# Will this change to a Trainium2 kernel pass its check?

The kernel runs 3 model parts in a row (opt, t5dec, granited) on the 8 cores of one Trainium2 chip. It is written with Tile and Bass and kept as a source tree under src/, which a build step joins into one file. The check builds it, runs it in the instruction-level simulator with the race detector on, and compares the outputs with a reference. The source before the change passes.

## The change

~~~diff
--- a/src/common/planner.py
+++ b/src/common/planner.py
@@ -30,11 +30,11 @@
         steps = []
         for n, load in enumerate(loads):
             time = 2 * prod(load.moves[0][1].shape) / (290e3 if window else 240e3)
-            hold = [self._milestone(window[0] + (window[1] - window[0]) * n / len(loads))] if window else []
+            hold = [self.milestone(window[0] + (window[1] - window[0]) * n / len(loads))] if window else []
             emit = lambda load=load: stream.single(load)
             steps.append(self.load(f"{name}.{n}", time, [*after, *hold], emit, "slow" if window else "lane"))
         return steps
-    def _milestone(self, work):
+    def milestone(self, work):
         done = 0.0
         for op in self.ops:
             if op.eng == "PE" and op.name.split(".")[0] in self.gemms:
--- a/src/opt/config.py
+++ b/src/opt/config.py
@@ -8,6 +8,7 @@
 WARM_UP = 13
 WINDOWS = {("up", 0): (1, 17), ("down", 0): (20, 39), ("qkvo", 1): (48, 53), ("up", 1): (62, 95), ("down", 1): (95, 125)}
 PREFETCH = {("down", 0): (85, 125), ("qkvo", 1): (126, 150)}
+SMALL = 55
 ARRIVALS = 44
 LATE = 0.0
 def input_shard_spec():
--- a/src/opt/layer.py
+++ b/src/opt/layer.py
@@ -1,4 +1,4 @@
-from src.opt.config import CHUNKS, LAYERS, PREFETCH, WINDOWS
+from src.opt.config import CHUNKS, LAYERS, PREFETCH, SMALL, WINDOWS
 from src.opt.attention import attention, out_proj
 from src.opt.consts import load_vectors, setup_consts
 from src.opt.first_norm import prompt
@@ -42,7 +42,8 @@
     for c in range(CHUNKS):
         for n, arrived in enumerate(finish(s, c, *parts[c])):
             store(s, c, n, arrived)
-def prefetch(s, groups):
+def prefetch(s, groups, small):
+    s.plan.load("next", 0.5, [s.plan.milestone(SMALL)], small)
     for (weights, window), loads in zip(PREFETCH.items(), groups):
         s.plan.loads("next", s.stream, loads, s.users[weights], window)
 
--- a/src/schedule.py
+++ b/src/schedule.py
@@ -22,8 +22,7 @@
     opt_stages.begin(opt)
     with opt.block():
         opt_stages.add_steps(opt)
-        load_gains(t5dec)
-        opt_stages.prefetch(opt, t5dec.loads.early())
+        opt_stages.prefetch(opt, t5dec.loads.early(), lambda: load_gains(t5dec))
         opt.plan.trace(opt.stream)
 def run_t5dec(t5dec, handed, granited):
     t5dec_stages.begin(t5dec, handed)
~~~

## Review

The diff moves load_gains(t5dec) from a direct call in src/schedule.py into a planned load step named next, held by a milestone of SMALL = 55. Where is load_gains defined, who calls it, and which lines read the gains or the milestone?

~~~text
$ grep -rnE 'load_gains|gains|_milestone|milestone|def prefetch|\.early\(' src
src/schedule.py:12:from src.t5dec.input import load_gains
src/schedule.py:25:        load_gains(t5dec)
src/schedule.py:26:        opt_stages.prefetch(opt, t5dec.loads.early())
src/common/planner.py:33:            hold = [self._milestone(window[0] + (window[1] - window[0]) * n / len(loads))] if window else []
src/common/planner.py:37:    def _milestone(self, work):
src/t5dec/layer.py:9:    input_gain, input_norm, input_norm_row, input_transpose, own_gains, own_residual, take_x,
src/t5dec/layer.py:25:    own_gains(k)
src/t5dec/input.py:7:def load_gains(k):
src/t5dec/input.py:43:def own_gains(k):
src/t5dec/input.py:46:    gains = k.tile("gains", [P, 2, 2], F32)
src/t5dec/input.py:47:    k.dve.tensor_copy(gains[:].rearrange("p n c -> p c n"), ps[:])
src/t5dec/input.py:48:    k.gain_c, k.gain_m = gains[:, 0, :], gains[:, 1, :]
src/opt/layer.py:45:def prefetch(s, groups):
src/granited/layer.py:5:from src.granited.consts import halve_gains, make_consts
src/granited/layer.py:30:            halve_gains(k)
src/granited/consts.py:31:    k.gains = tile("gains", [128, 2, LAYERS, 2], BF16)
src/granited/consts.py:34:        load(k.gains[:, which], src.rearrange("l (q t) -> q l t", t=2))
src/granited/consts.py:41:    k.half_gains = k.constant("half_gains", [128, 2, LAYERS, 2], F32)
src/granited/consts.py:47:def halve_gains(k):
src/granited/consts.py:48:    k.nc.vector.tensor_scalar(k.half_gains[:], k.gains[:], 0.5, None, op0=ALU.mult)
src/granited/residual.py:22:            self._gain(k.gains, self.sent).unsqueeze(2).to_broadcast([128, 2, B]),
src/granited/residual.py:35:        half = self._gain(k.half_gains, self.sent)
~~~

The grep put load_gains at src/t5dec/input.py line 7, its one call at src/schedule.py line 25, and own_gains at input.py line 43. Which tiles does load_gains fill, on which queue does it load, and which engine reads them?

~~~text
$ cat -n src/t5dec/input.py | sed -n '1,60p'
1	import concourse.bass as bass
2	from src.common.handover import interleaved
3	from src.common.matmul import turn
4	from src.common.names import ACTF, ALU, BF16, D, F32, KT, OWN, P
5	from src.common.norms import fast_root
6	from src.t5dec.config import EPS, SCALE, T
7	def load_gains(k):
8	    own = bass.ds(k.rank(k.sp) * OWN, OWN)
9	    k.stream.load(k.g_a_rows[:], k.ins["g_a"][:].rearrange("(h f) -> h f", h=2))
10	    for n, name in enumerate(("g_c", "g_m")):
11	        k.stream.load(k.own_gain_rows[n : n + 1, :], k.ins[name][own].unsqueeze(0))
12	def take_x(k, handed):
13	    k.handed = handed
14	    k.x_own = k.tile("x_own", [P, OWN], BF16)
15	    k.dve.tensor_copy(k.x_own[:], handed.own(k.rank(k.dve)))
16	def input_norm(k):
17	    junk = k.stage_tile("junk", [P, D], BF16)
18	    ssq, tmp = k.tile("ssq_a", [P, 2], F32), k.tile("tmp_a", [P, 4], F32)
19	    for h in range(2):
20	        half = slice(1024 * h, 1024 * h + 1024)
21	        k.act.activation(junk[:, half], k.handed.rows[:, half], ACTF.Square, accum_out=ssq[:, h : h + 1])
22	    total = k.tile("ssq_at", [P, 1], F32)
23	    k.dve.tensor_tensor(out=total[:], in0=ssq[:, 0:1], in1=ssq[:, 1:2], op=ALU.add)
24	    k.r_a = mean_root(k, total, tmp, "r_a")
25	    k.sc_a = k.tile("sc_a", [P, 1], F32)
26	    k.dve.tensor_scalar(out=k.sc_a[:], in0=k.r_a[:], scalar1=SCALE, scalar2=None, op0=ALU.mult)
27	def mean_root(k, total, tmp, name):
28	    out = k.tile(name, [P, 1], F32)
29	    k.dve.tensor_scalar(out=total[:], in0=total[:], scalar1=1.0 / D, scalar2=EPS, op0=ALU.mult, op1=ALU.add)
30	    fast_root(k.nc, out[:], total[:], tmp[:])
31	    return out
32	def input_norm_row(k):
33	    ps = k.bank("chain", [P, T], number=3)
34	    k.pe.matmul(ps[:], k.r_a[:].to_broadcast([P, P]), k.const.ident_f[:], start=True, stop=True)
35	    k.r_at = k.tile("r_at", [P, T], F32)
36	    k.dve.tensor_copy(k.r_at[:], ps[:])
37	def input_gain(k):
38	    ps = k.bank("chain", [P, 8, 2], BF16, 2)
39	    turn(k.nc, ps, [k.g_a_rows[:, OWN * u + c : OWN * u + OWN : 2] for u in range(4) for c in range(2)], k.const.ident)
40	    k.g_a = k.tile("g_a", [P, KT], F32)
41	    by_pair = "p (u b c) -> p u c b"
42	    k.dve.tensor_copy(k.g_a[:].rearrange(by_pair, u=4, b=2), ps[:].rearrange("p (u c) b -> p u c b", u=4))
43	def own_gains(k):
44	    ps = k.bank("chain", [P, 2, 2], BF16, 3)
45	    turn(k.nc, ps, interleaved(k.own_gain_rows), k.const.ident)
46	    gains = k.tile("gains", [P, 2, 2], F32)
47	    k.dve.tensor_copy(gains[:].rearrange("p n c -> p c n"), ps[:])
48	    k.gain_c, k.gain_m = gains[:, 0, :], gains[:, 1, :]
49	def input_transpose(k):
50	    k.h_t = k.stage_tile("h_t", [P, KT, T], BF16)
51	    for half in range(2):
52	        ps, tiles = k.bank("turn", [P, 8, P], BF16, half), slice(8 * half, 8 * half + 8)
53	        turn(k.nc, ps, [k.handed.tile(8 * half + j) for j in range(8)], k.const.ident)
54	        gain = k.g_a[:, tiles].unsqueeze(2).to_broadcast([P, 8, T])
55	        k.dve.tensor_tensor(out=k.h_t[:, tiles, :], in0=ps[:], in1=gain, op=ALU.mult)
56	def own_residual(k):
57	    ps = k.bank("chain", [P, 2, P], BF16, 3)
58	    turn(k.nc, ps, interleaved(k.x_own), k.const.ident)
59	    k.x_res = k.tile("x_res", [P, 2, T], F32)
60	    k.act.copy(k.x_res[:], ps[:])
~~~

The grep put the two calls that the src/schedule.py hunk changes in lines 25 and 26. In what order do begin, add_steps, load_gains, prefetch and trace run there, and what follows the block before t5dec uses the loaded gains?

~~~text
$ cat -n src/schedule.py | sed -n '1,60p'
1	from contextlib import ExitStack
2	from src.common.layer import Program
3	from src.common.order import settle
4	from src.granited import layer as granited_stages
5	from src.granited.config import B
6	from src.granited.consts import load_consts
7	from src.granited.plan import Granited
8	from src.opt import layer as opt_stages
9	from src.opt.plan import Opt
10	from src.t5dec import layer as t5dec_stages
11	from src.t5dec.ffn import send_output
12	from src.t5dec.input import load_gains
13	from src.t5dec.plan import T5dec
14	def run(tc, ins, outs):
15	    with ExitStack() as stack, tc.manual_schedule():
16	        program = Program(tc, stack.enter_context)
17	        opt, t5dec, granited = (make(program, ins[n], outs[n]) for n, make in enumerate((Opt, T5dec, Granited)))
18	        run_opt(opt, t5dec)
19	        rows = run_t5dec(t5dec, opt.handed, granited)
20	        run_granited(granited, rows)
21	def run_opt(opt, t5dec):
22	    opt_stages.begin(opt)
23	    with opt.block():
24	        opt_stages.add_steps(opt)
25	        load_gains(t5dec)
26	        opt_stages.prefetch(opt, t5dec.loads.early())
27	        opt.plan.trace(opt.stream)
28	def run_t5dec(t5dec, handed, granited):
29	    t5dec_stages.begin(t5dec, handed)
30	    with t5dec.block():
31	        t5dec.stream.until("t5dec.w_co")
32	        t5dec_stages.self_attention(t5dec)
33	        t5dec_stages.cross_attention(t5dec)
34	        load_consts(granited)
35	        granited.stream.until((0, "gu7"))
36	        t5dec_stages.feed_forward(t5dec)
37	        return send_output(t5dec, B)
38	def run_granited(granited, rows):
39	    granited_stages.begin(granited)
40	    with granited.block():
41	        granited_stages.take_x(granited, rows)
42	        x = granited_stages.decode(granited)
43	        settle(granited.tc, [*granited.stream.sections, *granited.ex.arrivals])
44	        granited_stages.finish(granited, x)
~~~

The grep put the milestone method at src/common/planner.py line 37 and its one caller at line 33. How does the planner place a load step, and what does the hold order?

~~~text
$ cat -n src/common/planner.py | sed -n '1,75p'
1	from math import prod
2	from src.common.order import behind
3	class Op:
4	    def __init__(self, name, eng, dur, deps, emit, lat, acquire, release, rank):
5	        self.name, self.eng, self.dur, self.emit = name, eng, dur, emit
6	        self.deps, self.lat = deps, lat
7	        self.acquire, self.release, self.rank = acquire, release, rank
8	        self.tail = 0.0
9	        self.start = self.end = self.traced = None
10	        self.hold = None
11	        self.alone = False
12	class Plan:
13	    HOPS = {("PE", "PE"): 0.2, ("PE", "*"): 0.15, ("*", "PE"): 0.12, ("*", "POOL"): 0.15}
14	    SLOW_LOADS = 3
15	    LOAD_SLACK = 20.0
16	    def __init__(self, slots, rank_of, gemms):
17	        self.ops, self.rank_of, self.gemms = [], rank_of, gemms
18	        slots = {**slots, "lane": 8, "slow": self.SLOW_LOADS}
19	        self.slots = {pool: [0.0] * n for pool, n in slots.items()}
20	        self.taken = dict.fromkeys(slots, 0)
21	    def add(self, name, eng, dur, deps=(), emit=None, lat=0.0, acquire=(), release=(), rank=0.0):
22	        rank += self.rank_of(name)
23	        op = Op(name, eng, dur, [d for d in deps if d is not None], emit, lat, acquire, release, rank)
24	        self.ops.append(op)
25	        return op
26	    def load(self, name, time, after, emit, lane="lane"):
27	        issue = self.add("W" + name, "SP", 0.47, after, emit, acquire=(lane,))
28	        return self.add("M" + name, "DMA", time, [issue], lat=2.0, release=[(issue, lane)])
29	    def loads(self, name, stream, loads, after=(), window=None):
30	        steps = []
31	        for n, load in enumerate(loads):
32	            time = 2 * prod(load.moves[0][1].shape) / (290e3 if window else 240e3)
33	            hold = [self._milestone(window[0] + (window[1] - window[0]) * n / len(loads))] if window else []
34	            emit = lambda load=load: stream.single(load)
35	            steps.append(self.load(f"{name}.{n}", time, [*after, *hold], emit, "slow" if window else "lane"))
36	        return steps
37	    def _milestone(self, work):
38	        done = 0.0
39	        for op in self.ops:
40	            if op.eng == "PE" and op.name.split(".")[0] in self.gemms:
41	                done += op.dur
42	                if done >= work:
43	                    return op
44	        raise AssertionError("the window lies ahead of the steps added so far")
45	    def named(self, name):
46	        return next(op for op in self.ops if op.name == name)
47	    def _hop(self, a, b):
48	        if a.eng == b.eng:
49	            return 0.0 if a.eng == "PE" else 0.04
50	        for key in ((a.eng, b.eng), (a.eng, "*"), ("*", b.eng)):
51	            if key in self.HOPS:
52	                return self.HOPS[key]
53	        return 0.08
54	    def _tails(self):
55	        for op in reversed(self.ops):
56	            op.tail += op.dur + op.lat
57	            for dep in op.deps:
58	                dep.tail = max(dep.tail, op.tail + self._hop(dep, op))
59	    def order(self, window=0.03):
60	        self._tails()
61	        users = {op: [] for op in self.ops}
62	        missing = {}
63	        for op in self.ops:
64	            missing[op] = len(op.deps)
65	            for dep in op.deps:
66	                users[dep].append(op)
67	        free, held = {}, {}
68	        ready = {op: 0.0 for op in self.ops if not missing[op]}
69	        placed = []
70	        def slot_time(op):
71	            slots = [(self.slots[a], self.taken[a]) for a in op.acquire]
72	            return max((times[n % len(times)] for times, n in slots), default=0.0)
73	        while ready:
74	            best = {}
75	            for op, at in ready.items():
~~~

planner.py lines 26 to 28 showed the load as an SP step with emit, holding a lane slot, and lines 37 to 44 returned a PE step as hold. Lines 59 to 75 only began the ordering. When does trace run emit, and what does it do with dependencies that are held?

~~~text
$ cat -n src/common/planner.py | sed -n '75,135p'
75	            for op, at in ready.items():
76	                start = max(at, free.get(op.eng, 0.0), slot_time(op))
77	                best.setdefault(op.eng, []).append((start, op))
78	            pick = None
79	            for cands in best.values():
80	                first = min(s for s, _ in cands)
81	                if first == float("inf"):
82	                    continue
83	                start, op = max(((s, o) for s, o in cands if s <= first + window), key=lambda c: c[1].tail + c[1].rank)
84	                if pick is None or start < pick[0]:
85	                    pick = (start, op)
86	            assert pick is not None, "the plan waits for a slot that nothing frees"
87	            start, op = pick
88	            op.start, op.end = start, start + op.dur
89	            free[op.eng] = op.end
90	            del ready[op]
91	            placed.append(op)
92	            for a in op.acquire:
93	                k = self.taken[a] % len(self.slots[a])
94	                self.taken[a] += 1
95	                self.slots[a][k] = float("inf")
96	                held[op, a] = k
97	            for taker, a in op.release:
98	                self.slots[a][held[taker, a]] = op.end + op.lat + 0.1
99	            for user in users[op]:
100	                missing[user] -= 1
101	                if not missing[user]:
102	                    ready[user] = max(d.end + d.lat + self._hop(d, user) for d in user.deps)
103	        assert len(placed) == len(self.ops), "the plan has a cycle"
104	        return placed
105	    def trace(self, stream):
106	        gemms, slow, sends = [], [], []
107	        for op in self.order():
108	            if op.acquire == ("slow",):
109	                held = [g for g in gemms[-30:] if g.end <= op.start - self.LOAD_SLACK][-1:]
110	                held += sends[-1:] + slow[-self.SLOW_LOADS :][: len(slow) >= self.SLOW_LOADS]
111	                stream.pace(*(before.traced for before in held))
112	                slow.append(op)
113	            if op.emit is not None:
114	                op.traced = op.emit()
115	            if op.eng == "PE" and op.traced is not None:
116	                gemms.append(op)
117	            if op.hold is not None:
118	                behind(stream.tc, op.traced, op.hold.traced, reason="leave the DMA engines to others")
119	            if op.alone:
120	                sends.append(op)
~~~

src/t5dec/input.py lines 8 to 11 showed load_gains filling g_a_rows and own_gain_rows through k.stream.load, with k.rank(k.sp) choosing the source of own_gain_rows. Where are these tiles placed, and where are rank, stream and the arena that holds them set?

~~~text
$ grep -rnE 'g_a_rows|own_gain_rows|def rank|\.rank\(|Stream\(|class Stream|def early|Arena|class .*Loads|def behind|def settle' src
src/common/layer.py:1:from src.common.arena import UNIT, Arena
src/common/layer.py:10:        self.arena, self.stream, self.ex, self.pipeline = Arena(tc, enter), Stream(tc), Exchange(tc), Pipeline(tc)
src/common/layer.py:13:    def rank(self, engine):
src/common/arena.py:49:class Arena:
src/common/stream.py:14:class Stream:
src/common/order.py:2:def behind(tc, instruction, *earlier, reason):
src/common/order.py:13:def settle(tc, instructions):
src/common/routes.py:11:def rank_of(arm):
src/t5dec/plan.py:23:        self.g_a_rows = vectors.tile("t5dec.g_a_rows", [2, 1024], BF16)
src/t5dec/plan.py:24:        self.own_gain_rows = vectors.tile("t5dec.own_gain_rows", [2, W], BF16)
src/t5dec/loads.py:12:class Loads:
src/t5dec/loads.py:38:    def early(self):
src/t5dec/input.py:8:    own = bass.ds(k.rank(k.sp) * OWN, OWN)
src/t5dec/input.py:9:    k.stream.load(k.g_a_rows[:], k.ins["g_a"][:].rearrange("(h f) -> h f", h=2))
src/t5dec/input.py:11:        k.stream.load(k.own_gain_rows[n : n + 1, :], k.ins[name][own].unsqueeze(0))
src/t5dec/input.py:15:    k.dve.tensor_copy(k.x_own[:], handed.own(k.rank(k.dve)))
src/t5dec/input.py:39:    turn(k.nc, ps, [k.g_a_rows[:, OWN * u + c : OWN * u + OWN : 2] for u in range(4) for c in range(2)], k.const.ident)
src/t5dec/input.py:45:    turn(k.nc, ps, interleaved(k.own_gain_rows), k.const.ident)
src/opt/plan.py:58:        self.own_column = self.pool.snap(first_column(BY_PARITY, self.rank(self.pool)))
src/opt/plan.py:59:        self.q = self.dve.snap(self.rank(self.dve) // 2)
src/opt/ranks.py:47:def rank_of(name):
src/opt/loads.py:16:        b = sync.snap(s.rank(sync) % 2)
src/granited/layer.py:16:    k.act.copy(k.x_own[:], handed.own(k.rank(k.act)))
src/granited/consts.py:32:    own = k.ins["g_a"][:, bass.ds(k.rank(k.sp) * OWN, OWN)]
~~~

The planner lines showed that trace runs the emit of each step that has one in order() order and calls stream.pace for slow steps; a lane step gets no pace of its own there. src/common/stream.py line 14 holds the Stream class. What do single and until issue, on which queue and semaphores, and what orders those loads?

~~~text
$ cat -n src/common/stream.py | sed -n '1,80p'
1	from dataclasses import dataclass, field
2	from itertools import cycle
3	from typing import Callable
4	from src.common.order import behind
5	@dataclass
6	class Load:
7	    key: object
8	    place: Callable
9	    moves: list
10	    lanes: int = 8
11	    holds: dict = field(default_factory=dict)
12	def whole(tile):
13	    return tile[:]
14	class Stream:
15	    LANES, SETS = 8, 2
16	    def __init__(self, tc):
17	        self.tc, self.sp = tc, tc.nc.sync
18	        self.sets = [[tc.alloc_semaphore(f"load{s}_{n}") for n in range(self.LANES)] for s in range(self.SETS)]
19	        self.turns = cycle(self.sets[0])
20	        self.marks = tc.alloc_semaphore("marks")
21	        self.marked, self.number = 0, {}
22	        self.fed = tc.alloc_semaphore("fed")
23	        self.queue, self.tiles, self.sections = [], {}, []
24	        self.held, self.held_at, self.newest = 0, {}, 0
25	    def add(self, loads):
26	        self.queue += loads
27	    def expect(self, *names):
28	        self.number |= {name: len(self.number) + n + 1 for n, name in enumerate(names)}
29	    def mark(self, name):
30	        self.marked += 1
31	        assert self.number[name] == self.marked, f"{name} is out of turn"
32	        assert self.marked > self.newest, f"{name} needs a load that waits for it"
33	        self.tc.nc.vector.nop().then_inc(self.marks, 1)
34	    def until(self, key):
35	        loads = []
36	        while not loads or loads[-1].key != key:
37	            loads.append(self.queue.pop(0))
38	        self.section(loads)
39	    def section(self, loads):
40	        self.sets.append(ring := self.sets.pop(0))
41	        pieces, count, done = [], [0] * self.LANES, {}
42	        for load in loads:
43	            tile = self.tiles[load.key] = load.place()
44	            for n, (cut, src) in enumerate(load.moves):
45	                lane = len(pieces) % load.lanes
46	                hold, pause = load.holds.get(n, (None, 0))
47	                self.held = max(self.held, self.number[hold] if hold else 0)
48	                pieces.append((ring[lane], count[lane], hold, pause, cut(tile), src))
49	                count[lane] += 16
50	                done.setdefault((ring[lane], count[lane]), []).append(tile)
51	            self.held_at[load.key] = self.held
52	        with self.tc.tile_critical(name=f"loads{len(self.sections)}", done=done) as section:
53	            for sem, before, hold, pause, out, src in pieces:
54	                if hold:
55	                    self.sp.wait_ge(self.marks, self.number[hold])
56	                if pause:
57	                    self.sp.nop(cycle_cnt=int(1200 * pause))
58	                if before:
59	                    self.sp.wait_ge(sem, before)
60	                self.sp.dma_start(out=out, in_=src).then_inc(sem, 16)
61	        self.sections.append(section.name)
62	    def __getitem__(self, key):
63	        self.newest = max(self.newest, self.held_at[key])
64	        return self.tiles[key]
65	    def feed(self, moves, engine, use, finish, tiles):
66	        self.sets.append(ring := self.sets.pop(0))
67	        with self.tc.tile_critical(done={(sem, 16): [] for sem in ring[: len(moves)]} | {(self.fed, 1): tiles}):
68	            for sem, (out, src) in zip(ring, moves):
69	                self.sp.dma_start(out=out, in_=src).then_inc(sem, 16)
70	            for n, sem in enumerate(ring[: len(moves)]):
71	                engine.wait_ge(sem, 16)
72	                use(n)
73	            engine.drain()
74	            finish().then_inc(self.fed, 1)
75	    def single(self, load):
76	        [(cut, src)], sem = load.moves, next(self.turns)
77	        tile, self.held_at[load.key] = load.place(), 0
78	        self.tiles[load.key] = tile
79	        with self.tc.tile_critical(name=f"loads{len(self.sections)}", done={(sem, 16): [tile]}) as section:
80	            self.sp.dma_start(out=cut(tile), in_=src).then_inc(sem, 16)
~~~

The grep put the tiles g_a_rows and own_gain_rows at src/t5dec/plan.py lines 23 and 24, in an object named vectors. Where is vectors opened, and when do T5dec loads and tiles get built?

~~~text
$ cat -n src/t5dec/plan.py | sed -n '1,60p'
1	from src.common.arena import KIB
2	from src.common.exchange import Landings
3	from src.common.layer import Layer
4	from src.common.names import BF16, F32, KT, N_CORES, P, U16
5	from src.t5dec import config
6	from src.t5dec.config import CH, FT, S, T, TH, W
7	from src.t5dec.loads import MARKS, Loads
8	EARLY = {
9	    "junk": 4, "s_self": 8, "p_self": 10, "pt_self": 11, "h_t": 12,
10	    **{f"prob{h}": 2 * h for h in range(4)}, **{f"prob_t{h}": 8 + 2 * h for h in range(4)}, "x2_gain": 12,
11	    **{f"gu{i}": i for i in range(5)}, **{f"act{i}": 8 + i / 2 for i in range(4)},
12	}
13	class T5dec(Layer):
14	    ARRIVALS = config.ARRIVALS
15	    def __init__(self, program, ins, out):
16	        super().__init__(program, "t5dec", ins, out)
17	        self.loads = Loads(self)
18	        self.early = self.area("early")
19	        self.units, self.sq = {}, []
20	        self.stream.expect(*MARKS)
21	        self.stream.add(self.loads.late())
22	        vectors = self.area("vectors")
23	        self.g_a_rows = vectors.tile("t5dec.g_a_rows", [2, 1024], BF16)
24	        self.own_gain_rows = vectors.tile("t5dec.own_gain_rows", [2, W], BF16)
25	    def place_tiles(self):
26	        tile = self.tile
27	        self.landings = Landings(self)
28	        landing = self.landings.place
29	        self.mix_g = landing("mix_g", [P, N_CORES, 2 * T])
30	        self.x2_land = landing("x2_g", [P, N_CORES, 2 * T + 4], U16)
31	        self.x2_g = self.x2_land[:].bitcast(BF16)
32	        self.cmix_a = [landing(f"cmix_a{h}", [P, N_CORES, TH]) for h in range(2)]
33	        self.cmix_b = landing("cmix_b", [P, N_CORES, 2 * TH])
34	        self.kt = tile("kt", [P, 2, S], BF16)
35	        self.y_g = landing("y_g", [P, N_CORES, W])
36	        self.v = tile("v", [P, CH, W], BF16)
37	        self.x3_land = landing("x3_g", [P, 2, N_CORES, 2 * TH + 4], U16)
38	        self.x3_g = self.x3_land[:].bitcast(BF16)
39	        self.hid_g = [landing(f"hid_g{i}", [P, N_CORES, T]) for i in range(FT)]
40	        self.mem_t = self.area("mem_t").tile("t5dec.mem_t", [P, CH, KT, P], BF16)
41	        self.qk_t = tile("qk_t", [P, 4, T], BF16)
42	        self.x2, self.x3 = (tile(name, [P, 2, T], F32) for name in ("x2", "x3"))
43	    def stage_tile(self, name, shape, dtype):
44	        return self.early.at(int(EARLY[name] * KIB), f"t5dec.{name}", shape, dtype)
45	    def weight(self, name):
46	        return self.stream[f"t5dec.{name}"]
47	    def by_parity(self, name, j):
48	        slot, c = divmod(j, 2)
49	        return self.weight(f"{name}{slot % 2}")[:, slot // 2 * 2 + c, :]
50	    def fill(self, tokens):
51	        for token in tokens.split():
52	            self.units.pop(token)()
53	def feature_tiles(x):
54	    return x.rearrange("t (h q s) -> t h s q", h=2, s=8)
~~~

The grep put class Arena at src/common/arena.py line 49, imported with UNIT by src/common/layer.py line 1. Which address ranges does the arena hand out, and which live ranges overlap the place where the T5dec gain tiles are likely set?

~~~text
$ cat -n src/common/arena.py | sed -n '1,80p'
1	from math import prod
2	from concourse import mybir
3	from src.common.names import F32, PSUM
4	KIB = 1024
5	BANK = 2048
6	UNIT = 32
7	DMA_UNIT = 256
8	TOP = 212_608
9	AREAS = {
10	    "program": {"const": (0, 4)},
11	    "opt": {
12	        "w2": (4, 36), "w3": (36, 68), "w0": (68, 100), "w1": (100, 132),
13	        "state": (132, 204),
14	    },
15	    "t5dec": {
16	        "weights": (4, 100),
17	        "mem_t": (100, 132), "early": (132, 148), "state": (148, 202.6875), "vectors": (204, TOP / KIB),
18	    },
19	    "granited": {
20	        "weights": (4, 156),
21	        "state": (156, 200.5), "consts": (202.6875, TOP / KIB),
22	        "first_x": (200.5, 202.6875), "gate": (200.5, 202.6875),
23	    },
24	}
25	BANKS = {
26	    "opt": {"acc": (0, 5), "s": (5, 2), "t": (7, 1)},
27	    "t5dec": {"turn": (0, 2), "fill": (2, 2), "chain": (4, 4)},
28	    "granited": {"chain": (0, 4), "keys": (4, 4)},
29	}
30	def size_of(shape, dtype):
31	    return prod(shape[1:]) * mybir.dt.size(dtype)
32	class Area:
33	    def __init__(self, arena, name, start, end):
34	        self.arena, self.name, self.start, self.next, self.end = arena, name, start, start, end
35	    def take(self, size, align=UNIT):
36	        first = -(-self.next // align) * align
37	        self.next = first + -(-size // UNIT) * UNIT
38	        assert self.next <= self.end, f"area {self.name} is {self.next - self.end} bytes too small"
39	        return first
40	    def tile(self, name, shape, dtype, align=UNIT):
41	        return self.arena.place(name, shape, dtype, self.take(size_of(shape, dtype), align))
42	    def at(self, offset, name, shape, dtype):
43	        assert self.start + offset + size_of(shape, dtype) <= self.end, f"{name} reaches beyond {self.name}"
44	        return self.arena.place(name, shape, dtype, self.start + offset)
45	    def ring(self, name, shape, dtype, turns, align=UNIT):
46	        size = -(-size_of(shape, dtype) // align) * align
47	        first = self.take(size * turns, align)
48	        return lambda: self.arena.place(name, shape, dtype, first, turns)
49	class Arena:
50	    def __init__(self, tc, enter):
51	        self.sbuf = enter(tc.sbuf_pool(name="arena", bufs=1))
52	        self.psum = enter(tc.tile_pool(name="banks", bufs=1, space=PSUM))
53	        self.count = 0
54	    def area(self, layer, name):
55	        return Area(self, f"{layer}.{name}", *(int(kib * KIB) for kib in AREAS[layer][name]))
56	    def place(self, name, shape, dtype, offset, turns=1):
57	        self.count += 1
58	        align = DMA_UNIT if offset % DMA_UNIT == 0 else None
59	        tag = f"{name}.ring" if turns > 1 else f"{name}.{self.count}"
60	        return self.sbuf.tile(shape, dtype, name=f"{name}.{self.count}", tag=tag, bufs=turns, offset=offset, align_bytes=align)
61	    def bank(self, layer, banks, shape, dtype=F32, number=None):
62	        self.count += 1
63	        (first, turns), name = BANKS[layer][banks], f"{layer}.{banks}"
64	        if number is not None:
65	            assert 0 <= number < turns, f"{name} has no bank {number}"
66	            first, turns = first + number, 1
67	        tag = f"{name}.ring" if turns > 1 else f"{name}.{self.count}"
68	        return self.psum.tile(shape, dtype, name=f"{name}.{self.count}", tag=tag, bufs=turns, offset=BANK * first)
~~~

The lines showed vectors at 204 KiB up to TOP and the opt state ending at 204 KiB in arena.py lines 13, 17 and 8. Stream.single takes next(self.turns), one of 8 semaphores, in stream.py line 76. How do load and pace, after line 80, order reuse of such a semaphore?

~~~text
$ cat -n src/common/stream.py | sed -n '74,125p'
74	            finish().then_inc(self.fed, 1)
75	    def single(self, load):
76	        [(cut, src)], sem = load.moves, next(self.turns)
77	        tile, self.held_at[load.key] = load.place(), 0
78	        self.tiles[load.key] = tile
79	        with self.tc.tile_critical(name=f"loads{len(self.sections)}", done={(sem, 16): [tile]}) as section:
80	            self.sp.dma_start(out=cut(tile), in_=src).then_inc(sem, 16)
81	        self.sections.append(section.name)
82	        return section.name
83	    def pace(self, *earlier):
84	        behind(self.tc, self.sp.nop(), *earlier, reason="pace the loads")
85	    def load(self, out, in_, queue=None):
86	        return (queue or self.sp).dma_start(out=out, in_=in_)
~~~

The new step is named next, without the dotted number that planner.py line 35 gives the steps of Plan.loads, and planner.py line 22 passes its name to rank_of, defined at src/opt/ranks.py line 47. Does rank_of accept the names Wnext and Mnext, and which rank do they get?

~~~text
$ cat -n src/opt/ranks.py | sed -n '1,75p'
1	TABLE = {
2	    "D": ((-203, -527, 557), (-1003, 169, -1005)),
3	    "d2a": ((-137, -1227, -312), (-392, -1008, -94)),
4	    "de": ((-1007, 368, 401), (-87, -318, -130)),
5	    "dk": ((-593, -998, -981), (176, -301, -132)),
6	    "dR": ((-1009, 451, -286), (-1203, -1425, -147)),
7	    "exp": ((-296, -1339, -435), (-216, 112, -1171)),
8	    "first": ((-322, -282, -1194), (0, 0, 0)),
9	    "hid": ((-283, -265, 98), (144, 437, -105)),
10	    "K": ((-83, -255, -243), (477, -560, -1083)),
11	    "ke": ((-56, 209, -943), (-1358, 101, 510)),
12	    "max": ((382, -217, -309), (-1003, -292, -296)),
13	    "mix": ((-320, -419, -726), (-1360, -288, -992)),
14	    "mixe": ((-45, -160, -934), (-1149, -168, 328)),
15	    "norm": ((-145, -100, -273), (-285, -162, -72)),
16	    "norm0": ((0, 0, 0), (-536, 119, 110)),
17	    "norm1": ((-317, -292, -276), (-281, -1367, -229)),
18	    "O": ((-264, 145, 49), (-675, -133, 174)),
19	    "o2a": ((-341, -1442, -959), (-940, 161, -25)),
20	    "oe": ((45, -1234, -160), (-632, -308, -971)),
21	    "ok": ((-224, 131, 214), (-1048, -317, -108)),
22	    "oR": ((-188, -1350, -1160), (-190, -1215, -408)),
23	    "out": ((0, 0, 0), (-1514, -1420, -643)),
24	    "PT": ((50, -880, -1044), (-295, -184, -1098)),
25	    "PTe": ((225, -202, -389), (-132, -342, 522)),
26	    "PV": ((160, 222, -446), (-291, 100, -1159)),
27	    "Q": ((-432, -260, 328), (-133, -330, -141)),
28	    "qe": ((-240, -1183, -1407), (-1493, 117, -203)),
29	    "S": ((-126, -98, -297), (-374, -123, -412)),
30	    "sq": ((-599, 164, -277), (-319, -600, -441)),
31	    "store": ((0, 0, 0), (-160, 115, -1404)),
32	    "U": ((-310, -165, -1031), (-396, -309, -615)),
33	    "ue": ((-291, 179, -137), (-615, 14, 377)),
34	    "V": ((-140, -251, -1045), (-319, 340, -1362)),
35	    "ve": ((-1149, -1491, -937), (599, -153, -265)),
36	    "wbias": ((-568, 0, 0), (-752, 0, 0)),
37	    "wdown": ((156, 0, 0), (-1015, 0, 0)),
38	    "wk": ((42, 0, 0), (-47, 0, 0)),
39	    "wo": ((-450, 0, 0), (-370, 0, 0)),
40	    "wq": ((-33, 0, 0), (-306, 0, 0)),
41	    "wup": ((-580, 0, 0), (-268, 0, 0)),
42	    "wv": ((-198, 0, 0), (-307, 0, 0)),
43	    "wx": ((242, 144, -174), (0, 0, 0)),
44	    "x1b": ((-315, -927, -424), (-1587, 122, -614)),
45	    "x2b": ((-35, -183, -1100), (0, 0, 0)),
46	}
47	def rank_of(name):
48	    kind, *rest = name.removeprefix("net.").removeprefix("fwd.").split(".")
49	    if len(rest) < 2 or not rest[0].isdigit():
50	        return 0
51	    layer, chunk = int(rest[0]), int(rest[1])
52	    if kind[0] in "WM":
53	        kind = "w" + kind[1:]
54	    elif len(rest) > 2 and kind in ("st", "stat", "tot", "var", "mean", "ln", "ex", "xn", "T", "gb", "h"):
55	        kind = "norm" + rest[2]
56	    elif kind in ("bn", "aggr", "ln", "ex", "xn", "xT", "gb", "xown", "xb"):
57	        kind, layer = "first", 0
58	    return TABLE[kind][layer][chunk] if kind in TABLE else 0
~~~

ranks.py lines 47 to 50 give Wnext and Mnext rank 0, and stream.py lines 85 and 86 show load as a plain SP dma_start that takes no turn of the ring. Where do input_gain, own_gains and load_consts stand, how does rank get its value, and who opens the vectors and consts areas?

~~~text
$ grep -rnE 'def rank\(|partition_id|ranks\b|input_gain\(|own_gains\(|load_consts\(|def (self_attention|cross_attention|feed_forward|begin|block|behind)\(|area\("(vectors|consts)|return .*rank|add_dep|acquire=\("|priority' src
src/schedule.py:34:        load_consts(granited)
src/common/handover.py:7:    return rank * OWN if split == BY_RANK else (rank % 2) * (D // 2) + (rank // 2) * OWN
src/common/handover.py:18:        return self.slots[:, bass.ds((rank % half) * 2 + rank // half, 1), :].rearrange("t r f -> t (r f)")
src/common/layer.py:12:        self.ranks = {}
src/common/layer.py:13:    def rank(self, engine):
src/common/layer.py:14:        if id(engine) not in self.ranks:
src/common/layer.py:15:            self.ranks[id(engine)] = engine.snap(engine.partition_id())
src/common/layer.py:16:        return self.ranks[id(engine)]
src/common/layer.py:27:    def block(self):
src/common/order.py:2:def behind(tc, instruction, *earlier, reason):
src/common/exchange.py:20:    def block(self, landings, arrivals):
src/t5dec/layer.py:13:def begin(k, handed):
src/t5dec/layer.py:17:def self_attention(k):
src/t5dec/layer.py:19:    input_gain(k)
src/t5dec/layer.py:25:    own_gains(k)
src/t5dec/layer.py:41:def cross_attention(k):
src/t5dec/layer.py:78:def feed_forward(k):
src/t5dec/plan.py:22:        vectors = self.area("vectors")
src/t5dec/input.py:37:def input_gain(k):
src/t5dec/input.py:43:def own_gains(k):
src/opt/sums.py:47:    return gathered, s.plan.add(f"x2b.{layer}.{c}", "DVE", 0.42, [apply, s.c_bias[2 * layer + 2]], emit, rank=-20)
src/opt/traffic.py:21:        return self.plan.add(f"net.{name}", "DMA", times[0], [trigger], lat=times[1] + LATE, release=release, rank=50)
src/opt/traffic.py:34:        return self._op(name, lambda: self.ex.to_rank_0(self._key(name), buf), deps, self.COLLECT)
src/opt/layer.py:8:def begin(s):
src/opt/mlp.py:39:                opened[i] = add(f"D.{layer}.{c}.{i}.0", "PE", dur, [*deps, opened.get(0)], mm, acquire=("acc",))
src/opt/consts.py:16:    a = add("warm", "PE", 0.42 * WARM_UP, [s.c_small], warm, acquire=("acc",))
src/opt/consts.py:54:        turned = add("vcol T", "PE", 0.1, [*rows[group], s.c_ident], columns, acquire=("t",), rank=-60 * group)
src/opt/plan.py:11:from src.opt.ranks import rank_of
src/opt/attention.py:25:    a = add(f"S.{tag}", "PE", n * COL + 0.08, deps, scores, acquire=("s",))
src/opt/attention.py:31:        b = add(f"max.{tag}.{r}", "DVE", 0.08 + n * 0.00104, [a, s.c_mask], row_max, acquire=("sm",), release=[(a, "s")] if r == 1 else ())
src/opt/attention.py:35:        exps.append(add(f"exp.{tag}.{r}", "ACT", 0.28 + n * 0.00083, [b], expo, acquire=("p",), release=[(b, "sm")]))
src/opt/attention.py:45:    t = add(f"PT.{tag}", "PE", 2 * n * COL + 0.08, probs, transposes, acquire=("t",), release=[(e, "p") for e in exps])
src/opt/attention.py:49:    u = add(f"PTe.{tag}", "DVE", 0.14 + 2 * n * 0.00052, [t], copy, acquire=("pt",), release=[(t, "t")])
src/opt/attention.py:54:    m = add(f"PV.{tag}", "PE", nk * 0.07 + 0.1, [u, *(done[i]["v"] for i in range(nk))], mix, acquire=("acc",), release=[(u, "pt")])
src/opt/attention.py:65:        done[i] = add(f"O.{layer}.{c}.{i}", "PE", 4 * 4 * P * COL, [*deps, done.get(0)], mm, acquire=("acc",))
src/opt/qkv.py:6:        op = s.plan.add(name, "PE", dur, [*h_ready, *loads], lambda: mm(range(KT)), acquire=("acc",))
src/opt/qkv.py:8:    first = s.plan.add(f"{name}.0", "PE", dur / 2, [h_ready[0], *loads], lambda: mm(range(HT)), acquire=("acc",))
src/opt/own_norm.py:34:    t = add(f"T.{tag}", "PE", 0.22, [apply], transposes, acquire=("t",))
src/granited/layer.py:9:def begin(k):
src/granited/consts.py:21:def load_consts(k):
(41 lines in all)
~~~

The grep showed rank caching one snap per engine at src/common/layer.py lines 14 to 16, vectors opened at src/t5dec/plan.py line 22, input_gain and own_gains at src/t5dec/layer.py lines 19 and 25, and load_consts at schedule.py line 34. It did not show who opens consts. Lib code on DMA waits was not read and stays open. Does the changed kernel pass the check?

## Verdict

1. The change emits the three gain loads as one SP step inside trace, after the milestone step, instead of before trace. Renaming milestone is consistent: the grep showed one definition and one caller.
2. Memory: arena.py lines 12 to 18 put the opt areas at 4 to 204 KiB and vectors from 204 KiB, so the loads overwrite no opt tile at any time. Granited consts does overlap vectors, but load_consts at schedule.py line 34 follows the gain readers in t5dec/layer.py lines 19 and 25.
3. Late data: trace at schedule.py line 27 runs the emit of each placed step that has one, and planner.py line 103 asserts that all are placed, before run_t5dec emits the readers. The loads still precede their reads in program order, so Tile likely adds the waits as before.
4. Semaphores: Stream.load (stream.py lines 85 and 86) is a plain dma_start and takes no turn of the ring, so single keeps its sequence of semaphores per load issued.
5. Plan: the name next gives rank 0 (ranks.py lines 49 and 50); the step takes one lane slot, released by its M step; emit returns None, which planner.py line 115 accepts. The value of k.rank is cached per engine.
6. Open: the SP step may shift later plan steps, and Tile's own DMA waits were not read. A cycle is the heaviest risk; the added load waits for no opt tile on the lines read, so it likely does not arise.

Forecast: passes.

## The check

~~~text
tile_stack_opt_t5dec_granited.py: 50 modules, 2447 lines
Relative error of output 0 in the simulator: 5.267e-03
Relative error of output 1 in the simulator: 6.748e-03
Relative error of output 2 in the simulator: 7.742e-03
1 passed
~~~

## What the pass rests on

The check passed, which answers the question of the verdict but not why. The vectors area lies from 204 KiB in src/common/arena.py line 17, and the opt state ends there in line 13. How does src/opt/plan.py, which the grep named, fill the opt state?

~~~text
$ cat -n src/opt/plan.py | sed -n '1,75p'
1	from collections import defaultdict
2	from src.common.arena import BANKS
3	from src.common.exchange import Landings
4	from src.common.handover import BY_PARITY, first_column
5	from src.common.layer import Layer
6	from src.common.names import BF16, F32, KT, N_CORES, OWN, P
7	from src.common.planner import Plan
8	from src.opt import config
9	from src.opt.config import CHUNKS, HT, LAYERS, T
10	from src.opt.loads import Weights
11	from src.opt.ranks import rank_of
12	from src.opt.traffic import Traffic
13	VROWS = {}
14	N_VROWS = [0, 0]
15	for _group, _name, _rows in ((0, "b_q", 2), (0, "b_k", 2), (1, "b_v", 2), (1, "b_up", HT)):
16	    VROWS[_name] = (_group, N_VROWS[_group], _rows)
17	    N_VROWS[_group] += _rows * LAYERS
18	OWN_NORMS = ((1, 0), (0, 1), (1, 1))
19	RINGS = {
20	    "sm": ([P, T], F32, 3), "p": ([P, T], BF16, 4), "pt": ([P, 2, CHUNKS, P], BF16, 2), "yp": ([P, N_CORES // 2, 2, P], BF16, 2),
21	}
22	class Opt(Layer):
23	    ARRIVALS = config.ARRIVALS
24	    def __init__(self, program, ins, out):
25	        super().__init__(program, "opt", ins, out)
26	        slots = {name: n for name, (*_, n) in RINGS.items()} | {name: BANKS["opt"][name][1] for name in ("acc", "t")}
27	        self.plan = Plan({**slots, "s": 1}, rank_of, gemms=tuple("QKVOUD"))
28	        self.traffic = Traffic(self.plan, self.ex)
29	        per = lambda name, shape, dt, n=CHUNKS: [self.tile(f"{name}{i}", shape, dt) for i in range(n)]
30	        self.landings = Landings(self)
31	        land = lambda name, shape, dt=BF16: [self.landings.place(f"{name}{i}", shape, dt) for i in range(CHUNKS)]
32	        self.h = land("h", [P, 2, N_CORES // 2, 2, P])
33	        self.m = land("m", [P, 3, 2, P])
34	        self.mix = land("mix", [P, 2, 2, P])
35	        self.hid = land("hid", [P, 2, HT, P])
36	        self.h_src = per("h_src", [P, 2, P], BF16)
37	        self.stat = per("stat", [P, 32], F32)
38	        self.stat_t = per("stat_t", [P, 32], F32)
39	        self.stats = land("stats", [P, N_CORES, 32], F32)
40	        self.vrow = [self.tile(f"vrow{i}", [n, P], BF16) for i, n in enumerate(N_VROWS)]
41	        self.vcol = [self.tile(f"vcol{i}", [P, n], F32) for i, n in enumerate(N_VROWS)]
42	        self.bias = self.tile("bias", [P, 4, OWN], BF16)
43	        self.first_gb = self.tile("first_gb", [P, 2, KT], BF16)
44	        self.first_gb32 = self.tile("first_gb32", [P, 2, KT], F32)
45	        self.own_gb = self.tile("own_gb", [P, 6, 2], BF16)
46	        self.own_gb32 = self.tile("own_gb32", [P, 6, 2], F32)
47	        self.q_t = per("q_t", [P, 2, P], BF16)
48	        self.k_t = per("k_t", [P, 2, T], BF16, LAYERS)
49	        self.v = per("v", [P, CHUNKS, OWN], BF16, LAYERS)
50	        self.res = [per(f"res{k}_", [P, OWN], F32) for k in range(2)]
51	        self.xn = per("xn", [P, OWN], BF16)
52	        self.rings = {name: self.state.ring(f"opt.{name}", *ring) for name, ring in RINGS.items()}
53	        self.first_h = []
54	        self.late_loads = []
55	        self.live = {}
56	        self.users = defaultdict(list)
57	        self.handed = None
58	        self.own_column = self.pool.snap(first_column(BY_PARITY, self.rank(self.pool)))
59	        self.q = self.dve.snap(self.rank(self.dve) // 2)
60	        self.weights = Weights(self)
61	    def sb(self, name):
62	        return self.rings[name]()
63	    def vec(self, name, layer, k):
64	        group, at, rows = VROWS[name]
65	        at += layer * rows + k
66	        return self.vcol[group][:, at : at + 1]
67	    def h_tile(self, layer, c, k):
68	        if layer == 0:
69	            return self.first_h[c][:, k * P : (k + 1) * P]
70	        return self.h[c][:, k // HT, k % HT // 2, k % 2, :]
71	    def by_rank(self, c):
72	        return self.h[c][:].rearrange("p s q i f -> p (s q) i f")
73	    def norm_vec(self, kind, layer, which, i):
74	        return self.own_gb32[:, 2 * OWN_NORMS.index((kind, layer)) + which, i : i + 1]
~~~

The arena places tiles by offset in one pool, in src/common/arena.py line 60, and plan.py lines 23 and 24 of src/t5dec place the gain tiles in the constructor. Which lines of lib/concourse/tile.py treat tiles whose bytes overlap, or a released tile?

~~~text
$ grep -rnE 'overlap|released tile|after (its )?release|waiting for tile slot' lib/concourse/tile.py
(library or docs, not printed)
~~~

opt/plan.py lines 32 to 52 list opt state tiles, but not the KiB they reach; that stays open. The grep in lib/concourse/tile.py pointed to lines 78, 596, 2147 and 2149 but did not show what an overlapped older tile does. Which lines there treat a read of a tile no instruction has written yet, or a released tile?

~~~text
$ grep -rnE 'never written|not written|unwritten|uninit|before (it is|any|being) writ|no writer|def release|released' lib/concourse
(library or docs, not printed)
~~~

The grep matched 88 lines in lib/concourse and listed the first 40; lib/concourse/timeline_sim.py line 176 shows an option check_uninitialized_reads whose default is True, but no listed line showed how an overlapped tile fares, so that stays open. The earlier grep put the gain readers in src/t5dec/layer.py lines 19 and 25: what stands ahead of them in self_attention?

~~~text
$ cat -n src/t5dec/layer.py | sed -n '11,50p'
11	from src.t5dec.mem_kv import mem_kv_units, values_pipeline
12	from src.t5dec.self_attn import project_qk, project_v, self_mix, self_output, self_scores, self_transpose
13	def begin(k, handed):
14	    k.place_tiles()
15	    mem_kv_units(k)
16	    take_x(k, handed)
17	def self_attention(k):
18	    k.fill("T0a T0b T1a T1b T2a T2b T3a T3b K0a K0b K1a K1b")
19	    input_gain(k)
20	    input_transpose(k)
21	    input_norm(k)
22	    project_qk(k, 0, "w_q")
23	    input_norm_row(k)
24	    own_residual(k)
25	    own_gains(k)
26	    k.fill("K2a K2b")
27	    project_qk(k, 1, "w_k")
28	    project_v(k)
29	    k.fill("K3a")
30	    self_scores(k)
31	    k.fill("K3b T4a T4b")
32	    self_transpose(k)
33	    k.fill("T5a-")
34	    self_mix(k)
35	    k.fill("T5a+ T5b T6a T6b K45a K45b")
36	    k.stream.until("t5dec.w_g")
37	    k.fill("T7a T7b K67a K67b")
38	    self_output(k, "V0a")
39	    k.stream.until("t5dec.w_u")
40	    k.fill("V0b")
41	def cross_attention(k):
42	    k.dve.memset(k.y_g[:, 1:, :], 0.0)
43	    values_pipeline(k, (1, 2, 3, 4))
44	    cross_query(k)
45	    k.stream.until("t5dec.w_dn")
46	    k.prob = [k.stage_tile(f"prob{h}", [P, S], BF16) for h in range(4)]
47	    k.prob_t = [k.stage_tile(f"prob_t{h}", [P, CH, P], BF16) for h in range(4)]
48	    k.scores, k.total = [], []
49	    cross_scores(k, 0)
50	    cross_exp(k, 0)
~~~

In self_attention, one fill stands ahead of input_gain at src/t5dec/layer.py line 19, and own_gains follows at line 25. Does the changed kernel fail when the three gain loads are issued after self_attention instead of in the opt block, before these two readers?

The gain loads are issued inside opt.plan.trace, before run_t5dec issues input_gain and own_gains, which read g_a_rows and own_gain_rows. So the loads precede these readers in program order, wherever the milestone puts them within the trace. The patch gives the planned step an empty emit and issues the loads after self_attention. Without the order, the readers meet bytes of g_a_rows that no load has filled, and the loads are issued after those readers, so the kernel should fail on a read of uninitialized SBUF.

~~~diff
--- a/src/schedule.py
+++ b/src/schedule.py
@@ -22,13 +22,14 @@
     opt_stages.begin(opt)
     with opt.block():
         opt_stages.add_steps(opt)
-        opt_stages.prefetch(opt, t5dec.loads.early(), lambda: load_gains(t5dec))
+        opt_stages.prefetch(opt, t5dec.loads.early(), lambda: None)
         opt.plan.trace(opt.stream)
 def run_t5dec(t5dec, handed, granited):
     t5dec_stages.begin(t5dec, handed)
     with t5dec.block():
         t5dec.stream.until("t5dec.w_co")
         t5dec_stages.self_attention(t5dec)
+        load_gains(t5dec)
         t5dec_stages.cross_attention(t5dec)
         load_consts(granited)
         granited.stream.until((0, "gu7"))
~~~

Bad read: the check should stop on a read of uninitialized bytes of g_a_rows, likely at the PE transposes of input_gain, src/t5dec/input.py line 39, before any output is compared; no deadlock and no race detector message.

~~~text
tile_stack_opt_t5dec_granited.py: 50 modules, 2448 lines
E   concourse.bass_interp.WorkerFailure: Worker process crashed during simulation: 1 (exit code 1), 2 (exit code 1), 3 (exit code 1), 7 (exit code 1)
E   Worker 1 raised bass_rust.NonfiniteError: t5dec.chain.501_10791 has 2048 nan elements, 100%
E   caused by RuntimeError: in instruction I-10801: OpDebugInfo(OpDebugInfoData { op_name: None, tensorizer_id: None, filename: Some("tile_stack_opt_t5dec_granited.py"), lineno: Some(1145), bass_funcname: Some("t5dec_input__input_gain"), kernel_name: Some("test_tile_stack_opt_t5dec_granited:timed_kernel"), 
E   (The other workers' errors are in this exception's `raised`, and on stderr.)
1 failed
~~~

## Why

In the changed kernel, opt.plan.trace in src/schedule.py issues the loads of g_a_rows and own_gain_rows, and run_t5dec issues their readers, input_gain and own_gains, after it. The failing run bears this order out for g_a_rows: with the loads issued after self_attention, worker 1 stopped in input_gain, where a t5dec.chain tile had 2048 NaN elements, 100%; input_gain turns g_a_rows into such a tile. The runs do not isolate own_gain_rows, the milestone, or the placement of vectors at 204 KiB (src/common/arena.py).

The try failed at input_gain as forecast, but its forecast slipped at the symptom: it named a read of uninitialized bytes of g_a_rows, while the printed error is a NonfiniteError on the chain tile.

In these runs, the kernel held with the gain loads issued before self_attention and failed with them issued after it.

Read before the verdict: src/t5dec/input.py:1-60, src/schedule.py:1-60, src/common/planner.py:1-75, src/common/planner.py:75-135, src/common/stream.py:1-80, src/t5dec/plan.py:1-60, src/common/arena.py:1-80, src/common/stream.py:74-125, src/opt/ranks.py:1-75.
